# Will this change to a Trainium2 kernel pass its check?

The kernel runs 3 model parts in a row (lintf, moonenc, read2) on the 8 cores of one Trainium2 chip. It is written with Tile and Bass and kept as a source tree under src/, which a build step joins into one file. The check builds it, runs it in the instruction-level simulator with the race detector on, and compares the outputs with a reference. The source before the change passes.

## The change

~~~diff
--- a/src/lintf/layer.py
+++ b/src/lintf/layer.py
@@ -41,7 +41,7 @@
     with exchange.open_(k, 2, t.part[1]) as cc:
         send_tiles(k, cc, t.part[1], t.yq)
 def total(k, t):
-    return other.Total(k, t)
+    other.total(k, t)
 def keep_rows(k, t):
     rows = k.nc.dram_tensor("y0_mine", [96, 1024], BF)
     for y0, cols in zip(t.y0, (slice(0, FIRST), slice(FIRST, WIDTH))):
--- a/src/lintf/plan.py
+++ b/src/lintf/plan.py
@@ -22,7 +22,7 @@
         ("w_dn", "moon", 54912, (128, 4, 1024), BF),
         *((f"h2A{c}", "flip", 32768 + 3072 * c, (128, 8, 2, 96), BF) for c in range(4)),
         ("hidT", "table", 0, (128, 4, 6, 128), BF),
-        ("part0", "flip", 0, (96, 8, 416), BF), ("part1", "flip", 6656, (96, 8, 608), BF),
+        ("part0", "flip", 0, (96, 8, 416), BF), ("part1", "moon", 0, (96, 8, 608), BF),
         ("sT", "live", 0, (128, 6, 2, 256), BF),
         ("qkT", "live", 6144, (128, 3, 768), BF),
         *((f"yp{i}", "live", 2048 * i, (128, 416), BF) for i in range(6)),
@@ -34,7 +34,7 @@
         ("res", "live", 13856, (96, 1024), F32),
         *((f"h2T{c}", "mail", 384 * c, (128, 2, 96), BF) for c in range(4)),
         ("h2", "live", 19616, (96, 1024), BF),
-        ("y0_0", "flip", 16384, (96, 416), BF), ("y0_1", "flip", 17216, (96, 608), BF),
+        ("y0_0", "mail", 0, (96, 416), BF), ("y0_1", "moon", 9984, (96, 608), BF),
     ])
     t.x = [getattr(t, f"x{i}") for i in range(6)]
     t.w = [t.w_q, t.w_k, t.w_v]
--- a/src/lintf/rest.py
+++ b/src/lintf/rest.py
@@ -1,5 +1,5 @@
 from src.common.arena import PSUM
-from src.common.core import counts
+from src.common.core import counts, touch, whole
 from src.common.products import product
 from src.lintf import finish
 from src.lintf.config import FIRST, HALF, TILES
@@ -27,18 +27,15 @@
         done[(k.e3, self.count)] = [t.hidT, t.w_dn, *(t.yq[i] for i in sorted(tiles)), *(k.banks[b] for b in BANKS)]
         if self.x is not None:
             done[(k.e1, 1)] = [self.x, t.y0[0]]
-class Total:
-    def __init__(self, k, t):
-        self.k, self.t = k, t
-    def fill(self):
+def total(k, t):
+    done = {}
+    with k.tc.tile_critical(name="lintf_rest", done=done):
+        touch(k.nc.vector, t.y0[1])
         for h in range(2):
-            finish.total(self.k, self.t, 1, h, BANKS[h]).then_inc(self.k.e2, 1)
-    def after(self):
-        for h in range(2):
-            self.k.nc.vector.wait_ge(self.k.e2, h + 1)
-            finish.add(self.k, self.t, 1, h, BANKS[h]).then_inc(self.k.e3, 1)
-    def end(self, done):
-        k, t = self.k, self.t
-        counts(done, (k.e2, 2))
-        done[(k.e3, 2)] = [t.y0[1], t.part[1], t.res, k.const.ones, k.const.b_mdown, k.const.ident, *(k.banks[b] for b in BANKS)]
+            finish.total(k, t, 1, h, BANKS[h]).then_inc(k.mm, 1)
+            k.nc.vector.wait_ge(k.mm, h + 1)
+            finish.add(k, t, 1, h, BANKS[h]).then_inc(k.mm_d, 1)
+        counts(done, (k.mm, 2))
+        done[(k.mm_d, 2)] = [t.y0[1], t.part[1], t.res, k.const.ones, k.const.b_mdown, k.const.ident, *(k.banks[b] for b in BANKS)]
+        whole(done)
 
--- a/src/moonenc/norm.py
+++ b/src/moonenc/norm.py
@@ -25,8 +25,6 @@
         put.then_inc((k.flip_a, k.flip_d)[g], 1)
     if beside:
         beside.after()
-    else:
-        warm.inline(k, PSUM["idle"], 2)
 def ready(k, left_a, left_d):
     k.nc.tensor.wait_ge(k.flip_a, left_a + 1)
     k.nc.tensor.wait_ge(k.flip_d, left_d + 1)
--- a/src/read2/gate.py
+++ b/src/read2/gate.py
@@ -1,18 +1,22 @@
 from src.common.arena import PSUM
-from src.common import constants, flips
+from src.common import constants, flips, warm
 from src.common.core import Act, Alu, counts, touch, whole
 from src.common.products import product
 from src.read2 import roots
 from src.read2.config import HID, KT, rows_of
-def fold(k, t):
-    done, gain = {}, constants.column(k, "read2_g_m")
-    with k.tc.tile_critical(name="read_fold", done=done):
+class Fold:
+    def __init__(self, k, t):
+        self.k, self.t = k, t
+    def fill(self):
+        warm.inline(self.k, PSUM["idle"], 13)
+    def after(self):
+        k, t, gain = self.k, self.t, constants.column(self.k, "read2_g_m")
         for kk in range(KT):
             n, w = rows_of(kk), t.w_gu[:, kk].rearrange("p j n -> p (j n)")
-            put = k.nc.gpsimd.tensor_scalar(w[:n], w[:n], gain[:n, kk:kk + 1], None, op0=Alu.mult)
-        k.nc.gpsimd.memset(t.hf[:, KT - 1:, :], 0.0).then_inc(k.e0, 1)
-        done[(k.e0, 1)] = [t.w_gu, t.hf, k.const.cols]
-        whole(done)
+            put = k.nc.vector.tensor_scalar(w[:n], w[:n], gain[:n, kk:kk + 1], None, op0=Alu.mult)
+        put.then_inc(k.e3, 1)
+    def end(self, done):
+        done[(self.k.e3, 1)] = [self.t.w_gu, self.k.const.cols]
 def hidden(k, t):
     nc, ps = k.nc, k.banks[PSUM["read.gate"]]
     roots.squares(k, t, t.xA[:])
--- a/src/read2/layer.py
+++ b/src/read2/layer.py
@@ -2,7 +2,7 @@
 from src.common.core import BF
 from src.read2 import enter, gate, gather, merge, readout
 def fold(k, t):
-    gate.fold(k, t)
+    return gate.Fold(k, t)
 def clear(k, t):
     merge.clear(k, t)
 def enter_and_share(k, t, x):
--- a/src/read2/merge.py
+++ b/src/read2/merge.py
@@ -1,15 +1,16 @@
 from src.common.arena import PSUM
 from src.common import flips, softmax, warm
 from src.common.core import Alu, AX, counts, touch, whole
-from src.read2.config import WIDTH
+from src.read2.config import KT, WIDTH
 BANKS = PSUM["read.merge"]
 def clear(k, t):
     done = {}
     with k.tc.tile_critical(name="read_clear", done=done):
         for one in t.oA:
             k.nc.gpsimd.memset(one[:], 0.0)
+        k.nc.gpsimd.memset(t.hf[:, KT - 1:, :], 0.0)
         k.nc.gpsimd.memset(t.stA[:], 1.0).then_inc(k.e0, 1)
-        done[(k.e0, 1)] = [*t.oA, t.stA]
+        done[(k.e0, 1)] = [*t.oA, t.stA, t.hf]
         whole(done)
 def weights(k, t):
     nc = k.nc
--- a/src/schedule.py
+++ b/src/schedule.py
@@ -42,17 +42,18 @@
     moonenc.attend_and_share(k, mt, 0, 4)
     table.run(k, rt, 4)
     moonenc.finish(k, mt, 0, 0, lintf.rest(k, lt, 6))
-    lintf.share_rest(k, lt)
-    n = weights.run("load_table5", n, moonenc_plan.qkvo_loads(mt, ins, 1) + dn1 + tables[:2] + tables[5:], pace=4)
-    moonenc.enter_and_share(k, mt, 1, mt.x, lintf.total(k, lt))
-    y0 = lintf.keep_rows(k, lt)
+    n = weights.run("load_table0", n, moonenc_plan.qkvo_loads(mt, ins, 1) + dn1 + tables[:2], pace=4)
+    moonenc.enter_and_share(k, mt, 1, mt.x)
     table.run(k, rt, 0)
     moonenc.attend_and_share(k, mt, 1, 4)
     table.run(k, rt, 1)
-    moonenc.finish(k, mt, 1, 0)
     n = weights.run("load_read", n, read2_plan.mlp_loads(rt, ins), pace=5)
-    read2.fold(k, rt)
+    moonenc.finish(k, mt, 1, 0, read2.fold(k, rt))
+    lintf.share_rest(k, lt)
+    n = weights.run("load_table5", n, tables[5:])
     read2.enter_and_share(k, rt, mt.x)
+    lintf.total(k, lt)
+    y0 = lintf.keep_rows(k, lt)
     read2.clear(k, rt)
     moonenc.round_rows(k, mt)
     read2.gate_and_share(k, rt)
~~~

## Review

The diff moves part1 from the flip arena to moon, and y0_0 and y0_1 to mail and moon, in src/lintf/plan.py. This read opens that plan to ask which tiles of the same layer share those arenas and offsets.

~~~text
$ cat -n src/lintf/plan.py | sed -n '1,60p'
1	from src.common.core import BF, F32
2	def place(k):
3	    t = k.arena.place_all("lintf", [
4	        *((f"x{i}", "table", 2048 * i, (128, 1024), BF) for i in range(6)),
5	        ("xT", "table", 12288, (128, 8, 768), BF),
6	        *((f"w_{n}", "table", 24576 + 2048 * j, (128, 8, 128), BF) for j, n in enumerate("qkv")),
7	        ("high", "table", 30720, (6, 384), BF),
8	        ("pairs", "table", 31488, (6, 384), BF),
9	        ("rows", "table", 32256, (6, 6, 128), BF),
10	        ("six", "table", 33792, (128, 6, 6), BF),
11	        ("b6", "table", 33888, (128, 8, 6), BF),
12	        ("sel", "table", 34016, (128, 12), BF), ("low", "table", 34048, (6, 1), F32), ("one", "table", 34080, (128, 1), F32),
13	        ("e", "table", 39936, (128, 3, 256), F32),
14	        ("w_g", "table", 43008, (128, 8, 3, 128), BF),
15	        ("qk", "table", 33792 + 320, (128, 3, 384), BF),
16	        ("g_row", "table", 36864, (1, 1024), BF), ("b_row", "table", 50688, (1, 1024), BF), ("b_qkv", "table", 52736, (1, 384), BF),
17	        ("state", "table", 53504, (128, 2, 65), BF),
18	        ("g_cols", "const", 1440, (128, 8), F32),
19	        ("w_o", "flip", 0, (128, 8, 1024), BF),
20	        ("w_up", "flip", 16384, (128, 8, 512), BF),
21	        ("b_up", "flip", 54272, (128, 4), F32),
22	        ("w_dn", "moon", 54912, (128, 4, 1024), BF),
23	        *((f"h2A{c}", "flip", 32768 + 3072 * c, (128, 8, 2, 96), BF) for c in range(4)),
24	        ("hidT", "table", 0, (128, 4, 6, 128), BF),
25	        ("part0", "flip", 0, (96, 8, 416), BF), ("part1", "flip", 6656, (96, 8, 608), BF),
26	        ("sT", "live", 0, (128, 6, 2, 256), BF),
27	        ("qkT", "live", 6144, (128, 3, 768), BF),
28	        *((f"yp{i}", "live", 2048 * i, (128, 416), BF) for i in range(6)),
29	        *((f"yq{i}", "table", 46080 + 1216 * i, (128, 608), BF) for i in range(6)),
30	        ("va", "flip", 51200, (128, 6, 2, 65), BF),
31	        ("mix", "live", 13856, (128, 6, 128), BF),
32	        ("mixT", "mail", 0, (128, 8, 6, 16), BF),
33	        ("mixA", "mail", 1856, (128, 8, 96), BF),
34	        ("res", "live", 13856, (96, 1024), F32),
35	        *((f"h2T{c}", "mail", 384 * c, (128, 2, 96), BF) for c in range(4)),
36	        ("h2", "live", 19616, (96, 1024), BF),
37	        ("y0_0", "flip", 16384, (96, 416), BF), ("y0_1", "flip", 17216, (96, 608), BF),
38	    ])
39	    t.x = [getattr(t, f"x{i}") for i in range(6)]
40	    t.w = [t.w_q, t.w_k, t.w_v]
41	    t.y0 = [t.y0_0, t.y0_1]
42	    t.h2A, t.h2T = [t.h2A0, t.h2A1, t.h2A2, t.h2A3], [t.h2T0, t.h2T1, t.h2T2, t.h2T3]
43	    t.yp, t.yq = ([getattr(t, f"{name}{i}") for i in range(6)] for name in ("yp", "yq"))
44	    t.part = [t.part0, t.part1]
45	    return t
46	def first_loads(t, ins):
47	    rows = [(t.g_row, t.g_row[:], ins["lintf_g_a"].rearrange("(o n) -> o n", o=1)), (t.b_row, t.b_row[:], ins["lintf_b_a"].rearrange("(o n) -> o n", o=1))]
48	    x = [(t.x[i], t.x[i][:], ins["lintf_x"][128 * i:128 * i + 128, :]) for i in range(6)]
49	    w = [(t.w[j], t.w[j][:], ins["lintf_w_" + n].rearrange("(p k) n -> p k n", p=128)) for j, n in enumerate("qkv")]
50	    own = [(t.b_qkv, t.b_qkv[:, 128 * j:128 * j + 128], ins["lintf_b_" + n].rearrange("(o n) -> o n", o=1)) for j, n in enumerate("qkv")]
51	    return [*rows, w[0], w[1], w[2], x[1], x[0], *own, *x[2:]]
52	FIRST_QUEUES = (0, 1, 0, 1, 0, 1) + 8 * (0,)
53	def later_loads(t, ins):
54	    loads = []
55	    for w, n, order, parts in ((t.w_o, "w_o", "(k p)", 4), (t.w_up, "w_mup", "(p k)", 2), (t.w_dn, "w_mdown", "(k p)", 2)):
56	        src = ins["lintf_" + n].rearrange(f"{order} n -> p k n", p=128)
57	        step = src.shape[1] // parts
58	        loads += [(w, w[:, c * step:(c + 1) * step, :], src[:, c * step:(c + 1) * step, :]) for c in range(parts)]
59	    return loads
~~~

The plan before the change shows part1 at flip 6656, y0_0 at flip 16384, y0_1 at flip 17216, res at live 13856 and yq at table 46080; the diff moves part1 to moon 0, y0_0 to mail 0 and y0_1 to moon 9984. This grep asks which tiles anywhere in src are placed in moon, mail, live or table.

~~~text
$ grep -rnE '"(moon|mail|live|table)", ' src
src/moonenc/plan.py:4:    rows = [(f"w_{n}{l}", "moon", 3328 * j, (KP, 4, 416), BF) for j, n in enumerate("qkv") for l in range(2)]
src/moonenc/plan.py:5:    rows += [(f"w_o{l}", "moon", 9984, (52, 8, 416), BF) for l in range(2)]
src/moonenc/plan.py:9:            (f"w_up{l}", "moon", at, (KP + 1, 4, 1664), BF),
src/moonenc/plan.py:10:            (f"w_dn{l}", "moon", at + 13312, (128, 13, 416), BF),
src/moonenc/plan.py:11:            (f"b_dn{l}", "moon", at + 24128, (1, 416), BF),
src/moonenc/plan.py:13:    return k.arena.place_all("moon", rows + [
src/moonenc/plan.py:14:        ("pT", "live", 0, (128, 4608), BF),
src/moonenc/plan.py:15:        ("turn", "live", 0, (96, 4, 8, 16, 2), F32),
src/moonenc/plan.py:16:        ("out", "live", 4096, (52, 8, 3, 96), BF),
src/moonenc/plan.py:17:        ("vB", "live", 4608, (52, 768), BF),
src/moonenc/plan.py:18:        ("gT", "live", 0, (128, 13, 96), BF),
src/moonenc/plan.py:19:        ("got", "live", 17952, (128, 8, 3, 96), BF),
src/moonenc/plan.py:23:        ("mix", "live", 9216, (128, 6, 52), BF),
src/moonenc/plan.py:24:        ("mixT", "live", 9856, (52, 8, 96), BF),
src/moonenc/plan.py:25:        ("hd_k", "live", 9216, (96, 8, 52), BF),
src/moonenc/plan.py:26:        ("hd_q", "live", 10048, (96, 8, 52), BF),
src/moonenc/plan.py:27:        ("mixA", "live", 11392, (52, 8, 96), BF),
src/moonenc/plan.py:28:        ("h", "live", 12928, (96, 416), BF),
src/moonenc/plan.py:29:        ("hT", "live", 24896, (128, 4, 96), BF),
src/moonenc/plan.py:30:        ("x", "live", 22848, (96, 416), F32),
src/moonenc/plan.py:31:        ("nm", "live", 24512, (128, 6), BF),
src/moonenc/plan.py:32:        ("inv", "live", 24544, (128, 6), F32),
src/moonenc/plan.py:33:        ("tab", "live", 24576, (96, 2, 16, 2), F32),
src/moonenc/plan.py:34:        ("raw", "live", 22848, (128, 6, 2, 16), BF),
src/moonenc/plan.py:35:        ("y1", "live", 12928, (96, 416), BF),
src/read2/plan.py:5:        *((f"tab{q}", "table", 9216 * q, (128, 8, 576), BF) for q in range(PAIRS)),
src/read2/plan.py:8:        ("P", "moon", 0, (128, 3, 512), BF),
src/read2/plan.py:9:        ("PT", "moon", 3072, (128, 3, 4, 128), BF),
src/read2/plan.py:10:        ("acc", "moon", 6144, (128, 576), F32),
src/read2/plan.py:11:        ("o", "mail", 0, (128, 576), BF),
src/read2/plan.py:12:        ("st", "mail", 1152, (128, 2), F32),
src/read2/plan.py:13:        ("diag", "moon", 9600, (128, 8, 128), BF),
src/read2/plan.py:14:        ("w_gu", "moon", 16640, (128, 5, 2, 192), BF),
src/read2/plan.py:15:        ("w_dn", "moon", 20480, (96, 2, 640), BF),
src/read2/plan.py:16:        ("x2", "moon", 23040, (16, 640), BF),
src/read2/plan.py:17:        ("sg", "moon", 24320, (128, 192), F32),
src/read2/plan.py:18:        ("hid", "moon", 25088, (128, 192), BF),
src/read2/plan.py:19:        ("hidT", "moon", 25472, (96, 2, 128), BF),
src/read2/plan.py:20:        ("xT", "mail", 1664, (128, 5, 16), BF),
src/read2/plan.py:21:        ("xA", "mail", 1856, (128, 8, 5, 16), BF),
(86 lines in all)
~~~

The lintf plan gave the arenas of the moved tiles, while the order of layers is not shown by it. The diff rewrites the middle of src/schedule.py; this read asks in which order the old calls stand and what precedes them.

~~~text
$ cat -n src/schedule.py | sed -n '1,72p'
1	from src.common import constants, core, norms, own, stream
2	from src.lintf import fold
3	from src.lintf import layer as lintf
4	from src.lintf import plan as lintf_plan
5	from src.moonenc import layer as moonenc
6	from src.moonenc import plan as moonenc_plan
7	from src.read2 import layer as read2
8	from src.read2 import plan as read2_plan
9	from src.read2 import table
10	def run(tc, ins, outs):
11	    k = core.Core(tc)
12	    k.const, k.norm, k.own = constants.place(k), norms.place(k), own.place(k)
13	    lt, mt, rt = lintf_plan.place(k), moonenc_plan.place(k), read2_plan.place(k)
14	    with tc.manual_schedule():
15	        program(k, lt, mt, rt, ins, outs)
16	    k.close()
17	def program(k, lt, mt, rt, ins, outs):
18	    weights = stream.Stream(k)
19	    tables = read2_plan.table_loads(rt, ins)
20	    n = weights.run("load_first", 0, lintf_plan.first_loads(lt, ins), queues=lintf_plan.FIRST_QUEUES)
21	    norms.prepare(k)
22	    constants.prepare(k)
23	    fold.selectors(k, lt)
24	    own.prepare(k)
25	    small = constants.late_loads(k.const, ins) + moonenc_plan.angle_loads(mt, ins)
26	    n = weights.run("load_lintf", n, lintf_plan.later_loads(lt, ins) + moonenc_plan.qkvo_loads(mt, ins, 0) + small)
27	    lintf.attend_and_share(k, lt)
28	    constants.turn_late(k)
29	    lintf.fold_up(k, lt, 5)
30	    lintf.project_and_share(k, lt)
31	    moonenc.heads(k, mt)
32	    moonenc.tables(k, mt)
33	    (up0, dn0), (up1, dn1) = (moonenc_plan.mlp_loads(mt, ins, l) for l in range(2))
34	    n = weights.run("load_moon0", n, up0 + dn0 + tables[2:3], pace=1)
35	    lintf.expand_and_share(k, lt, 10)
36	    table.run(k, rt, 2)
37	    lintf.finish(k, lt)
38	    n = weights.run("load_table3", n, tables[3:5], pace=2)
39	    moonenc.enter_and_share(k, mt, 0, lt.y0[0], lintf.rest(k, lt, 0, mt.x))
40	    table.run(k, rt, 3)
41	    n = weights.run("load_moon1", n, up1, pace=3)
42	    moonenc.attend_and_share(k, mt, 0, 4)
43	    table.run(k, rt, 4)
44	    moonenc.finish(k, mt, 0, 0, lintf.rest(k, lt, 6))
45	    lintf.share_rest(k, lt)
46	    n = weights.run("load_table5", n, moonenc_plan.qkvo_loads(mt, ins, 1) + dn1 + tables[:2] + tables[5:], pace=4)
47	    moonenc.enter_and_share(k, mt, 1, mt.x, lintf.total(k, lt))
48	    y0 = lintf.keep_rows(k, lt)
49	    table.run(k, rt, 0)
50	    moonenc.attend_and_share(k, mt, 1, 4)
51	    table.run(k, rt, 1)
52	    moonenc.finish(k, mt, 1, 0)
53	    n = weights.run("load_read", n, read2_plan.mlp_loads(rt, ins), pace=5)
54	    read2.fold(k, rt)
55	    read2.enter_and_share(k, rt, mt.x)
56	    read2.clear(k, rt)
57	    moonenc.round_rows(k, mt)
58	    read2.gate_and_share(k, rt)
59	    table.run(k, rt, 5)
60	    read2.sum_and_share(k, rt)
61	    halves = [(y0[:, 512 * c:512 * c + 512], outs[0][:, 512 * c:512 * c + 512]) for c in range(2)]
62	    read2.read_and_share(k, rt, halves, (mt.y1[:], outs[1]), 7)
63	    read2.finish(k, rt, outs[2], 30)
~~~

The grep listed 40 of its 86 lines, so it does not show every placement; schedule.py shows the old total inside moonenc.enter_and_share at line 47. The grep gave read2 tiles at moon 0 to 9600 and mail 0. This read of read2/plan.py asks what else read2 places beside part1, y0_1, y0_0 and res.

~~~text
$ cat -n src/read2/plan.py | sed -n '1,62p'
1	from src.common.core import BF, F32
2	from src.read2.config import GROUP, GROUPS, PAIRS
3	def place(k):
4	    t = k.arena.place_all("read", [
5	        *((f"tab{q}", "table", 9216 * q, (128, 8, 576), BF) for q in range(PAIRS)),
6	        *((f"wide{q}", "flip", 9216 * q, (128, 4, 1024), BF) for q in range(PAIRS)),
7	        *((f"last{q}", "flip", 9216 * q + 8192, (128, 512), BF) for q in range(PAIRS)),
8	        ("P", "moon", 0, (128, 3, 512), BF),
9	        ("PT", "moon", 3072, (128, 3, 4, 128), BF),
10	        ("acc", "moon", 6144, (128, 576), F32),
11	        ("o", "mail", 0, (128, 576), BF),
12	        ("st", "mail", 1152, (128, 2), F32),
13	        ("diag", "moon", 9600, (128, 8, 128), BF),
14	        ("w_gu", "moon", 16640, (128, 5, 2, 192), BF),
15	        ("w_dn", "moon", 20480, (96, 2, 640), BF),
16	        ("x2", "moon", 23040, (16, 640), BF),
17	        ("sg", "moon", 24320, (128, 192), F32),
18	        ("hid", "moon", 25088, (128, 192), BF),
19	        ("hidT", "moon", 25472, (96, 2, 128), BF),
20	        ("xT", "mail", 1664, (128, 5, 16), BF),
21	        ("xA", "mail", 1856, (128, 8, 5, 16), BF),
22	        ("xK", "moon", 27424, (128, 5, 128), BF),
23	        ("sq", "moon", 28704, (128, 5, 128), BF),
24	        ("yT", "mail", 0, (128, 8, 5, 16), BF),
25	        ("yA", "moon", 31264, (128, 8, 5, 16), BF),
26	        ("z", "moon", 32544, (128, 5, 16), F32),
27	        ("zT", "mail", 1664, (128, 5, 16), BF),
28	        ("hA", "mail", 1856, (128, 8, 5, 16), BF),
29	        ("hf", "moon", 34304, (128, 6, 128), BF),
30	        ("mx", "moon", 35840, (128, GROUPS), F32),
31	        ("sums", "moon", 35904, (128, GROUPS), F32),
32	        ("neg", "moon", 35968, (128, 4), F32),
33	        ("alpha", "moon", 36000, (128, 4), F32),
34	        ("wt", "moon", 36128, (128, 8), F32),
35	        ("all", "moon", 36160, (128, 8), F32),
36	        ("tiny", "moon", 36192, (128, 4), F32),
37	        ("ms", "moon", 36224, (128, 1), F32),
38	        ("rstd", "moon", 36256, (128, 1), F32),
39	        *((f"oA{g}", "moon", 41600 + 2304 * g, (128, 2, 576), BF) for g in range(4)),
40	        ("stA", "moon", 50816, (128, 8, 2), F32),
41	        ("res", "mail", 0, (128, 576), BF),
42	    ])
43	    t.oA = [getattr(t, f"oA{g}") for g in range(4)]
44	    for name in ("tab", "wide", "last"):
45	        setattr(t, name, [getattr(t, f"{name}{q}") for q in range(PAIRS)])
46	    return t
47	def mlp_loads(t, ins):
48	    out = []
49	    for j, n in enumerate(("w_gate", "w_up")):
50	        src = ins["read2_" + n]
51	        out.append((t.w_gu, t.w_gu[:, :4, j, :], src[:512].rearrange("(k p) n -> p k n", p=128)))
52	        out.append((t.w_gu, t.w_gu[:64, 4, j, :], src[512:]))
53	    src = ins["read2_w_down"].rearrange("(k p) n -> p k n", p=96)
54	    return out + [(t.w_dn, t.w_dn[:, :, :576], src), (t.w_dn, t.w_dn[:, :, 576:], src[:, :, 512:])]
55	def table_loads(t, ins):
56	    rows = 2 * GROUP
57	    return [(t.tab[q], t.tab[q][:], ins["read2_table"][rows * q:rows * q + rows].rearrange("(p b) n -> p b n", p=128)) for q in range(PAIRS)]
~~~

read2/plan.py puts o, yT and res at mail 0 over y0_0, diag at moon 9600 over y0_1, P and acc over part1, and w_gu at moon 16640. The load of w_gu now precedes moonenc.finish. The grep named moonenc/plan.py; this read asks where w_up1 and w_dn1 lie and what lines 20 to 22 place.

~~~text
$ cat -n src/moonenc/plan.py | sed -n '1,60p'
1	from src.common.core import BF, F32
2	from src.moonenc.config import KP
3	def place(k):
4	    rows = [(f"w_{n}{l}", "moon", 3328 * j, (KP, 4, 416), BF) for j, n in enumerate("qkv") for l in range(2)]
5	    rows += [(f"w_o{l}", "moon", 9984, (52, 8, 416), BF) for l in range(2)]
6	    for l in range(2):
7	        at = 16640 + 24960 * l
8	        rows += [
9	            (f"w_up{l}", "moon", at, (KP + 1, 4, 1664), BF),
10	            (f"w_dn{l}", "moon", at + 13312, (128, 13, 416), BF),
11	            (f"b_dn{l}", "moon", at + 24128, (1, 416), BF),
12	        ]
13	    return k.arena.place_all("moon", rows + [
14	        ("pT", "live", 0, (128, 4608), BF),
15	        ("turn", "live", 0, (96, 4, 8, 16, 2), F32),
16	        ("out", "live", 4096, (52, 8, 3, 96), BF),
17	        ("vB", "live", 4608, (52, 768), BF),
18	        ("gT", "live", 0, (128, 13, 96), BF),
19	        ("got", "live", 17952, (128, 8, 3, 96), BF),
20	        ("kB", "flip", 51200, (128, 768), BF),
21	        ("qB", "flip", 52736, (128, 768), BF),
22	        ("V", "flip", 54304, (128, 6, 53), BF),
23	        ("mix", "live", 9216, (128, 6, 52), BF),
24	        ("mixT", "live", 9856, (52, 8, 96), BF),
25	        ("hd_k", "live", 9216, (96, 8, 52), BF),
26	        ("hd_q", "live", 10048, (96, 8, 52), BF),
27	        ("mixA", "live", 11392, (52, 8, 96), BF),
28	        ("h", "live", 12928, (96, 416), BF),
29	        ("hT", "live", 24896, (128, 4, 96), BF),
30	        ("x", "live", 22848, (96, 416), F32),
31	        ("nm", "live", 24512, (128, 6), BF),
32	        ("inv", "live", 24544, (128, 6), F32),
33	        ("tab", "live", 24576, (96, 2, 16, 2), F32),
34	        ("raw", "live", 22848, (128, 6, 2, 16), BF),
35	        ("y1", "live", 12928, (96, 416), BF),
36	    ])
37	def weight(t, name, l):
38	    return getattr(t, f"{name}{l}")
39	def qkvo_loads(t, ins, l):
40	    out = []
41	    for n in "kqv":
42	        w = weight(t, f"w_{n}", l)
43	        out.append((w, w[:], ins[f"moonenc_w_{n}"][l].rearrange("(p k) n -> p k n", p=KP)))
44	    w = weight(t, "w_o", l)
45	    return out + [(w, w[:], ins["moonenc_w_o"][l].rearrange("(h e) n -> e h n", h=8))]
46	def mlp_loads(t, ins, l):
47	    up, dn, bd = (weight(t, n, l) for n in ("w_up", "w_dn", "b_dn"))
48	    return [
49	        (up, up[:KP], ins["moonenc_w_up"][l].rearrange("(p k) n -> p k n", p=KP)),
50	        (up, up[KP:, 3, :], ins["moonenc_b_up"][l].rearrange("(o n) -> o n", o=1)),
51	    ], [
52	        (dn, dn[:], ins["moonenc_w_down"][l].rearrange("(k p) n -> p k n", p=128)),
53	        (bd, bd[:], ins["moonenc_b_down"][l].rearrange("(o n) -> o n", o=1)),
54	    ]
55	def angle_loads(t, ins):
56	    return [(t.raw, t.raw[:, :, j, :], ins[n].rearrange("(i p) n -> p i n", p=128)) for j, n in enumerate(("moonenc_cos", "moonenc_sin"))]
~~~

w_up1 starts at moon 41600 (16640 + 24960), w_up0 at 16640 where w_gu goes, w_q, w_k, w_v and w_o lie under part1 and y0_1, and moonenc places nothing in mail. yq at table 46080 now stays live past table.run. schedule.py imports read2.table; which tiles does table.run touch, in what order and with which waits?

~~~text
$ cat -n src/read2/table.py | sed -n '1,60p'
1	from src.common.arena import PSUM
2	from src.common.core import counts, whole
3	def flip(k, t, q, b, base):
4	    if b >= 4:
5	        k.nc.tensor.wait_ge((k.flip_a, k.flip_d)[b % 2], b // 2 - 1)
6	    bank = k.half(base + b % 4)
7	    for kk in range(4):
8	        put = k.nc.tensor.transpose(bank[:, 128 * kk:128 * kk + 128], t.tab[q][:, b, 128 * kk:128 * kk + 128], k.const.ident[:])
9	    put.then_inc(k.flip, 1)
10	def keep(k, t, q, b, base):
11	    engine, event = ((k.nc.scalar, k.flip_a), (k.nc.vector, k.flip_d))[b % 2]
12	    engine.wait_ge(k.flip, b + 1)
13	    src = k.half(base + b % 4)[:, :512].rearrange("p (k v) -> p k v", k=4)
14	    (engine.tensor_copy if b % 2 else engine.copy)(t.wide[q][:, :, 128 * b:128 * b + 128], src).then_inc(event, 1)
15	def last(k, t, q, base):
16	    nc, bank = k.nc, k.half(base)
17	    nc.tensor.wait_ge(k.flip_a, 3)
18	    for b in range(4):
19	        for g in range(2):
20	            put = nc.tensor.transpose(bank[64 * g:64 * g + 64, 128 * b:128 * b + 128], t.tab[q][:, 4 * g + b, 512:], k.const.ident[:])
21	    put.then_inc(k.flip, 1)
22	    nc.scalar.wait_ge(k.flip, 9)
23	    nc.scalar.copy(t.last[q][:], bank[:, :512]).then_inc(k.flip_a, 1)
24	def run(k, t, q):
25	    done, b, base = {}, k.banks, PSUM["table"][0]
26	    with k.tc.tile_critical(name=f"table{q}", done=done):
27	        for n in range(8):
28	            flip(k, t, q, n, base)
29	            keep(k, t, q, n, base)
30	        last(k, t, q, base)
31	        counts(done, (k.flip, 9))
32	        done[(k.flip_a, 5)] = [t.tab[q], k.const.ident, t.wide[q], t.last[q], *b[base:base + 4]]
33	        done[(k.flip_d, 4)] = [t.wide[q], b[base + 1], b[base + 3]]
34	        whole(done)
~~~

table.py shows table.run writes wide and last and reads tab, with flip, flip_a and flip_d counted inside its critical; it touches no moon or mail tile. The diff passes Fold as beside to moonenc.finish and drops the else branch with a warm-up of 2 in norm.py. Which lines of src/moonenc/mlp.py take beside, and which use e3, mm or mm_d?

~~~text
$ grep -rnE 'beside|k\.e[0-3]|k\.mm|def |tile_critical|warm\.|exchange\.' src/moonenc/mlp.py
7:def up(k, t, l, g):
13:    put.then_inc(k.mm, 1)
14:def gelu(k, t, g):
16:    k.nc.scalar.wait_ge(k.mm, 2 + g)
18:                           Act.Gelu_apprx_tanh).then_inc(k.mm_a, 1)
19:def run(k, t, l, beside):
21:    norm.run(k, t, t.x[:], "moonenc_g_m", l, 0, 0, 0, 13, beside)
31:        nc.tensor.wait_ge(k.mm_a, g + 1)
34:    put.then_inc(k.mm, 1)
35:    nc.vector.wait_ge(k.mm, 5)
36:    nc.vector.tensor_tensor(t.x[:], out, t.x[:], op=Alu.add).then_inc(k.mm_d, 1)
~~~

mlp.py line 21 hands beside on to norm.run with 13 as the ninth argument and then counts mm, mm_a and mm_d itself. This read opens norm.py, which the diff edits, to ask how beside.fill and after are placed, which semaphores the norm counts, and what happens when beside is absent.

~~~text
$ cat -n src/moonenc/norm.py | sed -n '1,70p'
1	from src.common.arena import PSUM
2	from src.common import constants, flips, norms, warm
3	from src.moonenc.config import EPS, KP, KT, OWN
4	BANKS = PSUM["moon.norm"]
5	def run(k, t, x, gain, l, flipped, left_a, left_d, idle, beside=None):
6	    nc = k.nc
7	    gains = constants.column(k, gain, 4 * l)
8	    norms.stats(k, 0, x, OWN, EPS)
9	    norms.shift(k, 0, OWN)
10	    norms.scale(k, 0, t.h[:], x, OWN, nc.vector)
11	    if beside:
12	        beside.fill()
13	    else:
14	        warm.inline(k, PSUM["idle"], idle)
15	    nc.tensor.wait_ge(k.scaled, 1)
16	    for g in range(2):
17	        nc.tensor.wait_ge((k.flip_a, k.flip_d)[g], (left_a, left_d)[g])
18	        blocks = [t.h[:, n::KT] for n in (2 * g, 2 * g + 1)]
19	        flips.flip(k, BANKS[g], blocks, OWN).then_inc(k.flip, 1)
20	        engine = (nc.scalar, nc.vector)[g]
21	        engine.wait_ge(k.flip, flipped + g + 1)
22	        for j in range(2):
23	            n = 2 * g + j
24	            put = flips.gain_out(engine, t.hT[:KP, n, :], k.half(BANKS[g])[:KP, j * OWN:(j + 1) * OWN], gains[:KP, n:n + 1])
25	        put.then_inc((k.flip_a, k.flip_d)[g], 1)
26	    if beside:
27	        beside.after()
28	    else:
29	        warm.inline(k, PSUM["idle"], 2)
30	def ready(k, left_a, left_d):
31	    k.nc.tensor.wait_ge(k.flip_a, left_a + 1)
32	    k.nc.tensor.wait_ge(k.flip_d, left_d + 1)
~~~

norm.py calls fill before the transposes and after behind the four gain_out copies, two in each group, so Fold multiplies on vector inside the MLP critical. The layer.py hunk opens an exchange with 2 and part1; it now stands after moonenc.finish, ahead of load_table5 and read2.enter_and_share. Which opens use which number, and which line of src defines open_?

~~~text
$ grep -rnE 'open_\(|send_tiles|def (whole|touch|counts|place_all|total|add)\b|beside\.end|def keep_rows' src
src/common/arena.py:50:    def place_all(self, prefix, rows):
src/common/core.py:30:def counts(done, *pairs):
src/common/core.py:33:def whole(done):
src/common/core.py:37:def touch(engine, *tensors):
src/common/exchange.py:5:def open_(k, sems, *buffers):
src/moonenc/tail.py:21:            beside.end(done)
src/moonenc/layer.py:9:    with exchange.open_(k, 1, t.got) as cc:
src/moonenc/layer.py:14:    with exchange.open_(k, 1, t.mixA) as cc:
src/moonenc/enter.py:81:            beside.end(done)
src/read2/layer.py:9:    with exchange.open_(k, 1, t.xA) as cc:
src/read2/layer.py:14:    with exchange.open_(k, 1, t.yA) as cc:
src/read2/layer.py:19:    with exchange.open_(k, 1, t.hA) as cc:
src/read2/layer.py:25:    with exchange.open_(k, 5 + len(t.oA), t.stA, *t.oA, slot, room) as cc:
src/read2/readout.py:74:def total(k, t, c):
src/lintf/layer.py:9:    with exchange.open_(k, 1, t.mixA) as cc:
src/lintf/layer.py:20:    with exchange.open_(k, 5, *t.h2A) as cc:
src/lintf/layer.py:27:    with exchange.open_(k, 2, t.part[0]) as cc:
src/lintf/layer.py:29:        send_tiles(k, cc, t.part[0], t.yp)
src/lintf/layer.py:30:def send_tiles(k, cc, part, tiles):
src/lintf/layer.py:41:    with exchange.open_(k, 2, t.part[1]) as cc:
src/lintf/layer.py:42:        send_tiles(k, cc, t.part[1], t.yq)
src/lintf/layer.py:43:def total(k, t):
src/lintf/layer.py:45:def keep_rows(k, t):
src/lintf/finish.py:10:def total(k, t, c, h, bank):
src/lintf/finish.py:14:def add(k, t, c, h, bank):
src/lintf/scores.py:21:def add(k, t, i, h):
~~~

The grep shows the number is the second parameter, sems, of open_ in src/common/exchange.py line 5, and that beside.end is called in tail.py line 21 and enter.py line 81. This read of exchange.py asks what guards part1 against early peers and when the source tiles of a send, such as yq, count as free.

~~~text
$ cat -n src/common/exchange.py | sed -n '1,75p'
1	from concourse import mybir
2	from concourse.replica_groups import get_cc_xor_peer_info
3	CORES = [list(range(8))]
4	BITS = mybir.dt.uint16
5	def open_(k, sems, *buffers):
6	    return k.tc.collective(replica_groups=CORES, shared_outs=[b[:] for b in buffers], sems=sems)
7	def gather(cc, n, into, source, pattern, sent=None):
8	    return cc.remote_dma_broadcast_einops(into, source, remote_sem=cc.sems[n], repeat=pattern, local_sem=cc.sems[sent] if sent else None)
9	def scatter(cc, n, into, source, pattern, sent=None):
10	    return cc.remote_dma_broadcast_einops(into, source, remote_sem=cc.sems[n], rearrange=pattern, local_sem=cc.sems[sent] if sent else None)
11	def to_first(k, cc, *sends):
12	    peers = {}
13	    for arm in k.tc.SwitchCoreId([mybir.EngineType.Pool]):
14	        rank = arm.logical % 8
15	        for r in range(8):
16	            peers[r] = get_cc_xor_peer_info(arm.logical - rank + r, r, node_id_4=arm.node_id_4)
17	        mine = peers[rank]
18	        for sems, buffers, source in sends:
19	            group = 8 // len(buffers)
20	            cc.remote_dma(buffers[rank // group][:, rank % group].bitcast(BITS), source[:].bitcast(BITS), remote_sem=cc.sems[sems[rank // group]],
21	                          pid=mine.peer_pid, routing_id=mine.peer_routing_id, dma_engine_mask=mine.peer_dma_mask)
22	        if rank == 0:
23	            for sems, buffers, _ in sends:
24	                group = 8 // len(buffers)
25	                for g, (n, buffer) in enumerate(zip(sems, buffers)):
26	                    gain = sum(peers[r].peer_dma_mask.bit_count() for r in range(group * g, group * g + group))
27	                    cc.wait_inc(cc.sems[n], gain, acquire=[buffer[:]])
28	def arrived(cc, n, gain, *buffers):
29	    cc.wait_inc(cc.sems[n], gain, acquire=[b[:] for b in buffers])
30	def left(k, cc, n, sends, *sources):
31	    cc.wait_inc(cc.sems[n], sends * k.nc.gpsimd.remote_dma_broadcast_local_sem_inc, acquire_for_writing=[s[:] for s in sources],
32	                block_collective=True)
33	def release(cc, n, *buffers):
34	    return cc.remote_sem_update_broadcast(cc.sems[n], release=[b[:] for b in buffers]).ins.remote_sem_inc()
35	def credited(cc, n, gain):
36	    cc.wait_inc(cc.sems[n], gain, block_collective=True)
37	def rows_in_pieces(k, cc, first, slot, pieces, other, room):
38	    views = [view(slot, source) for source, _ in pieces]
39	    arrived(cc, first, gather(cc, first, views[0], pieces[0][0], "R p n -> S R p n"), slot)
40	    beside = view(room, other[0])
41	    arrived(cc, first + 1, gather(cc, first + 1, beside, other[0], "R p n -> S R p n"), room)
42	    store_rows(k, views[0], pieces[0][1])
43	    credit = release(cc, first + 2, slot)
44	    store_rows(k, beside, other[1])
45	    credited(cc, first + 2, credit)
46	    arrived(cc, first + 3, gather(cc, first + 3, views[1], pieces[1][0], "R p n -> S R p n"), slot)
47	    store_rows(k, views[1], pieces[1][1])
48	def view(slot, source):
49	    rows, width = source.shape
50	    return slot.rearrange("r n -> (r n)")[:8 * rows * width].rearrange("(r p n) -> r p n", r=8, p=rows)
51	def store_rows(k, every, out):
52	    rows = out.rearrange("(i r a) n -> i r a n", i=6, r=8)
53	    for i in range(6):
54	        k.nc.sync.dma_start(out=rows[i], in_=every[:, 16 * i:16 * i + 16, :])
~~~

Exchange.py shows open_ hands the buffers to the collective as shared_outs, and gather and scatter pass one of the block's own sems as local_sem if sent is given and not 0, else None; whether send_tiles gives it is not shown. Still open are y0_0 over h2T, yq under tab5, y0 until keep_rows. The grep put place_all in src/common/arena.py: does it let Tile order overlapping tiles, and how large are the arenas?

~~~text
$ cat -n src/common/arena.py | sed -n '1,80p'
1	from concourse import mybir
2	BF, F32 = mybir.dt.bfloat16, mybir.dt.float32
3	SIZE = {BF: 2, F32: 4}
4	REGIONS = {
5	    "const": (0, 6400),
6	    "mail": (6400, 3392),
7	    "moon": (9792, 66560),
8	    "table": (76352, 55296),
9	    "flip": (131648, 55296),
10	    "live": (186944, 25888),
11	}
12	TOTAL = 212832
13	BANKS, PAIRED = 8, 4
14	PSUM = {
15	    "lintf.flip": (0, 1),
16	    "lintf.sums": (5, 6, 7, 5),
17	    "lintf.qkv": (2, 3), "lintf.heads": 5,
18	    "lintf.rows": 4,
19	    "lintf.scores": 6, "lintf.state": 7,
20	    "lintf.mix": (0, 1, 0),
21	    "lintf.project": (0, 1), "lintf.norm2": (2, 3),
22	    "lintf.up": (0, 1, 2, 3, 4, 5, 6, 7), "lintf.down": (0, 1, 2, 3),
23	    "lintf.finish": 0, "lintf.rest": (1, 6),
24	    "moon.angles": 5, "moon.norm": (7, 5), "moon.k_q": (0, 2), "moon.v": (4, 5), "moon.heads": (3, 6),
25	    "moon.scores": (0, 1),
26	    "moon.rows": 4, "moon.by_token": 7, "moon.weights": (5, 6),
27	    "moon.mix": (7, 0, 2),
28	    "moon.project": 0, "moon.up": (1, 2, 3), "moon.down": 4,
29	    "read.enter": 0, "read.gate": 0, "read.roots": (1, 5), "read.hid": 2, "read.down": (3, 4),
30	    "read.logits": (0, 1, 2, 3), "read.flip": (4, 5), "read.out": (6, 7), "read.merge": (0, 4),
31	    "table": (0, 1, 2, 3),
32	    "idle": 6,
33	}
34	class Arena:
35	    def __init__(self, nc):
36	        self.nc, self.base, self.placed = nc, -(-nc.sbuf_base // 32) * 32, {}
37	        self.slab = nc.sbuf_tensor("slab", [128, TOTAL // 4], F32)
38	        self.slab.__enter__()
39	    def close(self):
40	        self.slab.__exit__(None, None, None)
41	    def place(self, name, region, at, shape, dtype):
42	        first, size = REGIONS[region]
43	        need = SIZE[dtype]
44	        for n in shape[1:]:
45	            need *= n
46	        assert at % 32 == 0 and at + need <= size, f"{name}: {at} + {need} bytes in {region} ({size})"
47	        assert name not in self.placed, name
48	        self.placed[name] = self.nc.alloc_sbuf_tensor_at(name, list(shape), dtype, offset=self.base + first + at)
49	        return self.placed[name]
50	    def place_all(self, prefix, rows):
51	        out = type(prefix, (), {})()
52	        for name, region, at, shape, dtype in rows:
53	            setattr(out, name, self.place(f"{prefix}_{name}", region, at, shape, dtype))
54	        return out
~~~

Mail is 3392 bytes from slab offset 6400; Arena.place puts each of its tiles at a fixed offset with alloc_sbuf_tensor_at, and arena.py itself shows no ordering of overlaps. Idle is bank 6, also in lintf.rest (1, 6). This read of lintf/layer.py, named by the diff, asks which sends wait for h2T and yq to leave, and what share_rest and keep_rows touch.

~~~text
$ cat -n src/lintf/layer.py | sed -n '1,60p'
1	from src.common import exchange, warm
2	from src.common.core import BF, whole
3	from src.lintf import attend, fold, mlp, outproj
4	from src.lintf import finish as last
5	from src.lintf import rest as other
6	from src.lintf.config import FIRST, WIDTH
7	def attend_and_share(k, t):
8	    attend.run(k, t)
9	    with exchange.open_(k, 1, t.mixA) as cc:
10	        gain = exchange.scatter(cc, 0, t.mixA[:], t.mixT[:].rearrange("p s i a -> p s (i a)"), "R p S t -> S p R t")
11	        exchange.arrived(cc, 0, gain, t.mixA)
12	def fold_up(k, t, idle):
13	    done = {}
14	    with k.tc.tile_critical(name="lintf_fold", done=done):
15	        warm.inline(k, 3, idle)
16	        fold.up(k, t)
17	        fold.up_uses(k, t, done)
18	        whole(done)
19	def project_and_share(k, t):
20	    with exchange.open_(k, 5, *t.h2A) as cc:
21	        outproj.run(k, t)
22	        gains = {c: exchange.gather(cc, c, t.h2A[c][:], t.h2T[c][:], "R p k t -> S p R k t", sent=4) for c in mlp.ORDER}
23	        for c in mlp.ORDER:
24	            exchange.arrived(cc, c, gains[c], t.h2A[c])
25	        exchange.left(k, cc, 4, 4, *t.h2T)
26	def expand_and_share(k, t, idle):
27	    with exchange.open_(k, 2, t.part[0]) as cc:
28	        mlp.run(k, t, idle)
29	        send_tiles(k, cc, t.part[0], t.yp)
30	def send_tiles(k, cc, part, tiles):
31	    gain = 0
32	    for i, rows in enumerate(tiles):
33	        gain += exchange.scatter(cc, 0, part[16 * i:16 * i + 16], rows[:], "R (S a) n -> S a R n", sent=1)
34	    exchange.arrived(cc, 0, gain, part)
35	    exchange.left(k, cc, 1, len(tiles), *tiles)
36	def finish(k, t):
37	    last.first(k, t)
38	def rest(k, t, first, x=None):
39	    return other.Groups(k, t, first, x)
40	def share_rest(k, t):
41	    with exchange.open_(k, 2, t.part[1]) as cc:
42	        send_tiles(k, cc, t.part[1], t.yq)
43	def total(k, t):
44	    return other.Total(k, t)
45	def keep_rows(k, t):
46	    rows = k.nc.dram_tensor("y0_mine", [96, 1024], BF)
47	    for y0, cols in zip(t.y0, (slice(0, FIRST), slice(FIRST, WIDTH))):
48	        k.nc.sync.dma_start(out=rows[:, cols], in_=y0[:])
49	    return rows
~~~

layer.py answers the sends: project_and_share waits for h2T (lines 22 and 25), send_tiles waits for yq (lines 33 and 35), and share_rest touches part1 and yq. keep_rows reads both y0 tiles by sync DMA. Code of enter.py, tail.py, core.py and stream.py was not read and stays open. Does the changed kernel pass the check?

## Verdict

1. The change runs share_rest and total after the second moonenc.finish, moves part1 to moon 0, y0_0 to mail 0 and y0_1 to moon 9984, and moves the w_gu scaling to vector inside that MLP.
2. Old part1 (flip 6656) and y0 (flip 16384) lie under wide0 and wide1 (read2/plan.py 6), which table.run writes (table.py 14). Table 0 and 1 now precede total, and the new places leave flip.
3. part1 ends at 8*608*2 = 9728, below w_o1 and y0_1 at 9984. It overlaps w_q1, w_k1 and w_v1. In the schedule the sends of yq follow moonenc.finish and the got and mixA exchanges, so they likely come after those reads.
4. y0_0 replaces h2T, whose sends are awaited (layer.py 22, 25). o, yT and res at mail 0 follow keep_rows in the schedule, likely ordered by Tile; xT starts at mail 1664.
5. tab5 overlaps yq; its load now follows share_rest, which awaits the sends (layer.py 35).
6. w_gu at moon 16640 to 20480 lies over layer 0 weights; w_up1 starts at 41600. Fold counts e3, while mlp.py counts mm, mm_a and mm_d.
7. Open: enter.py without beside, the idle bank 6 in done, the default pace of the load, touch on y0_1. The idle bank weighs most, and likely comes out harmless.

Forecast: passes.

## The check

~~~text
tile_stack_lintf_moonenc_read2.py: 48 modules, 2019 lines
Relative error of output 0 in the simulator: 2.978e-03
Relative error of output 1 in the simulator: 3.474e-03
Relative error of output 2 in the simulator: 1.018e-02
1 passed
~~~

## What the pass rests on

The kernel passed, with relative errors 2.978e-03, 3.474e-03 and 1.018e-02, so the open points did no harm there. A late keep_rows needs a y0_0 that table.run cannot overwrite. With y0_0 back at flip 16384, does the read in layer.py line 48 fail?

The place of y0_0 in mail keeps the first columns of the lintf rows alive until keep_rows, which now follows both table.run 0 and table.run 1. At flip 16384 y0_0 ends at 16384 + 416*2 = 17216, inside wide1, which spans flip 9216 to 9216 + 4*1024*2 = 17408 (read2/plan.py line 6). keep in table.py line 14 then writes wide1 over y0_0 before the sync DMA of layer.py line 48 reads it. The order of the two is likely still settled, so the fault should be a bad read instead of a race.

~~~diff
--- a/src/lintf/plan.py
+++ b/src/lintf/plan.py
@@ -34,7 +34,7 @@
         ("res", "live", 13856, (96, 1024), F32),
         *((f"h2T{c}", "mail", 384 * c, (128, 2, 96), BF) for c in range(4)),
         ("h2", "live", 19616, (96, 1024), BF),
-        ("y0_0", "mail", 0, (96, 416), BF), ("y0_1", "moon", 9984, (96, 608), BF),
+        ("y0_0", "flip", 16384, (96, 416), BF), ("y0_1", "moon", 9984, (96, 608), BF),
     ])
     t.x = [getattr(t, f"x{i}") for i in range(6)]
     t.w = [t.w_q, t.w_k, t.w_v]
~~~

The build should pass and the simulator should stop with a bad read: the DMA of keep_rows at layer.py line 48 reads y0_0 and is likely reported as potentially conflicting with the wide1 tensor.

~~~text
tile_stack_lintf_moonenc_read2.py: 48 modules, 2019 lines
E   concourse.bass_interp.WorkerFailure: Worker process crashed during simulation: 1 (exit code 1), 2 (exit code 1), 3 (exit code 1), 5 (exit code 1), 6 (exit code 1), 7 (exit code 1)
E   Worker 1 raised RuntimeError: Attempt to read data for sbuf tensor timed_kernel/lintf_y0_0_170 (id: 83) accessed memory that's potentially conflicting with
E     - timed_kernel/read_wide1_215 (debug: Some(OpDebugInfo(OpDebugInfoData { op_name: None, tensorizer_id: None, filename: Some("tile_stack_lintf_moonenc_read2.py"), lineno: Some(51), bass_funcname: Some("common_arena__Arena.place"), kernel_name: Some("test_tile_stack_lintf_moonenc_read2:timed_kernel"), 
E    [len(self.mem_ids) = 175]
E   caused by RuntimeError: in instruction I-2991: OpDebugInfo(OpDebugInfoData { op_name: None, tensorizer_id: None, filename: Some("tile_stack_lintf_moonenc_read2.py"), lineno: Some(966), bass_funcname: Some("lintf_layer__keep_rows"), kernel_name: Some("test_tile_stack_lintf_moonenc_read2:timed_kernel"), 
E   (The other workers' errors are in this exception's `raised`, and on stderr.)
1 failed
~~~

## Why

In src/schedule.py the change puts lintf.keep_rows after table.run 0 and 1, and src/lintf/plan.py moves y0_0 from flip 16384 to mail 0. wide1, which keep in src/read2/table.py writes, covers flip 9216 to 17408, so the old place of y0_0, 16384 to 17216, lies inside it. With y0_0 put back there and the rest of the change kept, the run failed: keep_rows read lintf_y0_0, and the message named read_wide1 as potentially conflicting. That bears out the move of y0_0. The runs do not isolate the moves of part1 and y0_1, the later load of tab5, or the w_gu scaling on vector.

In these versions y0_0 held where keep_rows stood ahead of table.run 1 or y0_0 lay outside wide1, and failed where keep_rows followed table.run 1 with y0_0 inside wide1.

Read before the verdict: src/lintf/plan.py:1-60, src/schedule.py:1-72, src/read2/plan.py:1-62, src/moonenc/plan.py:1-60, src/read2/table.py:1-60, src/moonenc/norm.py:1-70, src/common/exchange.py:1-75, src/common/arena.py:1-80, src/lintf/layer.py:1-60.
